# Will this change to a Trainium2 kernel pass its check?

The kernel runs 3 model parts in a row (retnet, t5enc, opt) on the 8 cores of one Trainium2 chip. It is written with Tile and Bass and kept as a source tree under src/, which a build step joins into one file. The check builds it, runs it in the instruction-level simulator with the race detector on, and compares the outputs with a reference. The source before the change passes.

## The change

~~~diff
--- a/src/common/output.py
+++ b/src/common/output.py
@@ -1,7 +1,6 @@
 from concourse import mybir
 from concourse.replica_groups import get_cc_xor_peer_info
-from src.common.costs import EVACUATE
-from src.common.dims import CORES, FS, J, P
+from src.common.dims import CORES, D, FS, J, P
 from src.common.env import BF
 from src.common.evac import copy
 from src.common.transpose import transpose_blocks
@@ -12,36 +11,41 @@
         way = lambda r, arm=arm: get_cc_xor_peer_info(arm.logical - arm.logical % CORES + r, r, node_id_4=arm.node_id_4)
         yield rank, way
 class Results:
-    def __init__(self, env):
-        self.env = env
-    def send(self, index, chunk, rows):
+    def __init__(self, env, fast):
+        self.env, self.fast = env, fast
+    def place(self, index, block):
+        exchange = self.env.exchange
+        if index not in self.fast:
+            return exchange.met[index][block.start : block.stop, :]
+        first, n = block.start % P, block.start // P
+        return exchange.features[1][first : first + block.size, n * D : (n + 1) * D]
+    def send(self, index, chunk, pieces):
         cc, slot = self.env.exchange.cc, self.env.exchange.slots[f"o{index}{chunk.index}"]
-        met = self.env.exchange.met[index]
         for rank, way in arms(self.env):
             to = way(rank)
-            for i, b in enumerate(chunk.blocks):
+            for block, rows in pieces:
                 cc.remote_dma(
-                    met[b.start : b.stop, rank * FS : (rank + 1) * FS], rows(i), remote_sem=slot,
+                    self.place(index, block)[:, rank * FS : (rank + 1) * FS], rows, remote_sem=slot,
                     pid=to.peer_pid, routing_id=to.peer_routing_id, dma_engine_mask=to.peer_dma_mask,
                 )
-    def store(self, index, chunk):
-        env, cc = self.env, self.env.exchange.cc
-        rows = env.exchange.met[index][chunk.start : chunk.stop, :]
+    def store(self, index, chunk, blocks):
+        env, cc, out = self.env, self.env.exchange.cc, self.env.outs[index]
         for rank, way in arms(env):
             if rank == 0:
-                inc = len(chunk.blocks) * sum(way(r).peer_dma_mask.bit_count() for r in range(CORES))
-                cc.wait_inc(env.exchange.slots[f"o{index}{chunk.index}"], inc, acquire=[rows])
-                env.nc.gpsimd.dma_start(out=env.outs[index][chunk.start : chunk.stop, :], in_=rows)
+                inc = len(blocks) * sum(way(r).peer_dma_mask.bit_count() for r in range(CORES))
+                places = [self.place(index, b) for b in blocks]
+                cc.wait_inc(env.exchange.slots[f"o{index}{chunk.index}"], inc, acquire=places)
+                for b, place in zip(blocks, places):
+                    env.nc.gpsimd.dma_start(out=out[b.start : b.stop, :], in_=place)
 def deliver(env, mine, chunk, index, wait):
     env.before_send(60)
-    tiles = []
-    for b in chunk.blocks:
-        tiles.append(env.tile(f"rows_out_{chunk.index}", [P, FS], BF))
-        turned = transpose_blocks(env, "small", [mine[:, j, b.here] for j in range(J)])
-        copy(env, tiles[-1][0 : b.size, :].rearrange("p (j q) -> p j q", q=P), turned)
-        yield 0
-    env.results.send(index, chunk, lambda i: tiles[i][0 : chunk.blocks[i].size, :])
+    blocks = chunk.parts
+    rows = env.tile(f"rows_out_{chunk.index}", [P, len(blocks), FS], BF)
+    for i, b in enumerate(blocks):
+        turned = transpose_blocks(env, "wide", [mine[:, j, b.here] for j in range(J)])
+        copy(env, rows[0 : b.size, i, :].rearrange("p (j q) -> p j q", q=P), turned)
+    yield 0
+    env.results.send(index, chunk, [(b, rows[0 : b.size, i, :]) for i, b in enumerate(blocks)])
     yield wait
-    env.results.store(index, chunk)
-    yield EVACUATE
+    env.results.store(index, chunk, blocks)
 
--- a/src/layout.py
+++ b/src/layout.py
@@ -6,6 +6,7 @@
 from src.t5enc import plan as t5enc
 from src.t5enc.config import EPS as T5_EPS
 LIMIT = 212_800
+FAST = (2,)
 EPSILONS = sorted({RET_EPS, RET_EPS_HEAD, T5_EPS, OPT_EPS})
 _COMMON = [
     ("zeros", 512, 1),
@@ -40,8 +41,8 @@
     ("send_0", 768, 2),
     ("send_1", 768, 2),
     ("send_2", 384, 2),
-    ("rows_out_0", 512, 3),
-    ("rows_out_1", 512, 3),
+    ("rows_out_0", 1536, 1),
+    ("rows_out_1", 1536, 1),
     ("out_0", 1536, 1),
     ("out_1", 1536, 1),
     ("res_0", 3072, 1),
--- a/src/main.py
+++ b/src/main.py
@@ -37,6 +37,6 @@
         env.stream = WeightStream(env, env.arena.pool, layout.LIMIT)
         layout.add_loads(env.stream, ins, lambda: env.t5_done)
         env.vectors = Vectors(env, layout.vectors(ins))
-        env.exchange, env.results = Exchange(env, ctx), Results(env)
+        env.exchange, env.results = Exchange(env, ctx), Results(env, layout.FAST)
         schedule.run(env)
 
--- a/src/opt/layer.py
+++ b/src/opt/layer.py
@@ -60,5 +60,5 @@
             yield from residual.add(env, stream.place, arrivals, stream.x, after, f"opt{i}.b_down")
             if not last:
                 yield from stream.update_mean()
-        yield from output.deliver(env, after, c, 2, 5_000)
+        yield from output.deliver(env, after, c, 2, 4_000)
 
--- a/src/retnet/inputs.py
+++ b/src/retnet/inputs.py
@@ -38,7 +38,7 @@
     out = env.tile(f"res_{chunk.index}", [P, J, chunk.size], F32)
     for i, b in enumerate(chunk.blocks):
         rows = own[:, i, :]
-        turned = transpose_blocks(env, "small", [rows[:, j * P : (j + 1) * P] for j in range(J)])
+        turned = transpose_blocks(env, "wide", [rows[:, j * P : (j + 1) * P] for j in range(J)])
         copy(env, out[:, :, b.here], turned)
     return out
 
--- a/src/retnet/retention.py
+++ b/src/retnet/retention.py
@@ -40,7 +40,7 @@
     yield 3 * EVACUATE
     for i, b in enumerate(blocks):
         gated = norm.gated(i)
-        turned = transpose_blocks(env, "small", [gated[:, e * P : (e + 1) * P] for e in range(config.KV_TILES)])
+        turned = transpose_blocks(env, "wide", [gated[:, e * P : (e + 1) * P] for e in range(config.KV_TILES)])
         copy(env, out[:, :, b.here], turned)
         yield 0
     yield EVACUATE
~~~

## Review

The diff sends rows of output 2 into exchange.features[1] instead of exchange.met[2]. Where are features, met, slots, results and parts defined and used over the whole of src/?

~~~text
$ grep -rnE 'features|\bmet\b|slots|results|\.parts|def parts' src
src/main.py:40:        env.exchange, env.results = Exchange(env, ctx), Results(env)
src/retnet/layer.py:41:            self.res[c] = inputs.own_features(env, c, own[c])
src/retnet/inputs.py:37:def own_features(env, chunk, own):
src/common/output.py:18:        cc, slot = self.env.exchange.cc, self.env.exchange.slots[f"o{index}{chunk.index}"]
src/common/output.py:19:        met = self.env.exchange.met[index]
src/common/output.py:24:                    met[b.start : b.stop, rank * FS : (rank + 1) * FS], rows(i), remote_sem=slot,
src/common/output.py:29:        rows = env.exchange.met[index][chunk.start : chunk.stop, :]
src/common/output.py:33:                cc.wait_inc(env.exchange.slots[f"o{index}{chunk.index}"], inc, acquire=[rows])
src/common/output.py:43:    env.results.send(index, chunk, lambda i: tiles[i][0 : chunk.blocks[i].size, :])
src/common/output.py:45:    env.results.store(index, chunk)
src/common/dims.py:33:    def parts(self):
src/common/env.py:13:        self.consts = self.vectors = self.stream = self.exchange = self.results = None
src/common/exchange.py:16:        self.features = [tile(f"h_{c}", [P, KT * ROW]) for c in range(CHUNKS)]
src/common/exchange.py:17:        self.parts = [tile(f"met_{c}", [P, J, CORES, TOKENS]) for c in range(CHUNKS)]
src/common/exchange.py:20:        self.met = [env.nc.dram_tensor(f"met_{i}", list(out.shape), BF) for i, out in enumerate(env.outs)]
src/common/exchange.py:21:        every = [t[:] for t in (*self.features, *self.parts, *self.rows.values())] + [t[:, :] for t in self.met]
src/common/exchange.py:25:        self.slots = dict(zip(names, self.cc.sems))
src/common/exchange.py:27:        inc = self.cc.remote_dma_broadcast_einops(dst, src, remote_sem=self.slots[slot], **pattern)
src/common/exchange.py:30:        self.cc.wait_inc(self.slots[slot], inc, acquire=[dst])
src/common/exchange.py:33:        return place.cut(self.features[place.buffer][:], KT, place.pad)
src/common/exchange.py:35:        tile = self.parts[place.buffer][:, j, :, :]
src/opt/qkv.py:26:    for b in chunk.parts:
~~~

The grep located features at src/common/exchange.py:16, met at 20, slots at 25, and parts as a property at src/common/dims.py:33. How large is features[1], where is it placed, and which receives go through it?

~~~text
$ cat -n src/common/exchange.py | sed -n '1,70p'
1	from math import prod
2	from src.common.costs import PER_COLUMN, SEND, SOURCE
3	from src.common.dims import CORES, J, KT, P
4	from src.common.env import BF, F32
5	GROUPS = [list(range(CORES))]
6	CHUNKS, SLOTS = 2, 3
7	TOKENS = 384
8	ROW = 388
9	SWAP = "R p S t -> S p R t"
10	GATHER = "R p t -> S p R t"
11	GATHER_ROWS = "R p m t -> S (R p) m t"
12	class Exchange:
13	    def __init__(self, env, ctx):
14	        self.env = env
15	        tile = lambda name, shape, dtype=BF: env.tile(name, shape, dtype)
16	        self.features = [tile(f"h_{c}", [P, KT * ROW]) for c in range(CHUNKS)]
17	        self.parts = [tile(f"met_{c}", [P, J, CORES, TOKENS]) for c in range(CHUNKS)]
18	        self.rows = {f"s{c}": tile(f"stat_rows_{c}", [CORES, TOKENS], F32) for c in range(SLOTS)}
19	        self.rows |= {f"v{c}": tile(f"dev_rows_{c}", [CORES, TOKENS // 2], F32) for c in (0, 2)}
20	        self.met = [env.nc.dram_tensor(f"met_{i}", list(out.shape), BF) for i, out in enumerate(env.outs)]
21	        every = [t[:] for t in (*self.features, *self.parts, *self.rows.values())] + [t[:, :] for t in self.met]
22	        names = [f"{kind}{c}{j}" for c in range(SLOTS) for kind in "hr" for j in range(J)]
23	        names += [*self.rows] + [f"o{i}{c}" for i in range(len(env.outs)) for c in range(CHUNKS)]
24	        self.cc = ctx.enter_context(env.tc.collective(replica_groups=GROUPS, sems=len(names), shared_outs=every))
25	        self.slots = dict(zip(names, self.cc.sems))
26	    def send(self, dst, src, slot, after=SOURCE, **pattern):
27	        inc = self.cc.remote_dma_broadcast_einops(dst, src, remote_sem=self.slots[slot], **pattern)
28	        columns = prod(src.shape[1:]) / (CORES if "rearrange" in pattern else 1)
29	        self.env.fabric = max(self.env.fabric, self.env.now + after) + PER_COLUMN * columns
30	        self.cc.wait_inc(self.slots[slot], inc, acquire=[dst])
31	        return self.env.fabric + SEND
32	    def feature_view(self, place):
33	        return place.cut(self.features[place.buffer][:], KT, place.pad)
34	    def part_view(self, place, j):
35	        tile = self.parts[place.buffer][:, j, :, :]
36	        return place.cut(tile.rearrange("p r t -> p (r t)"), CORES)
37	    def expect(self, time):
38	        self.env.expected.append(time)
39	    def gather(self, place, j, src, after):
40	        dst = self.feature_view(place).rearrange("p (r j) t -> p r j t", j=J)[:, :, j, 0 : place.n]
41	        return self.send(dst, src, f"h{place.slot}{j}", after, repeat=GATHER)
42	    def swap(self, place, j, src):
43	        return self.send(self.part_view(place, j), src, f"r{place.slot}{j}", rearrange=SWAP)
44	    def gather_rows(self, place, src, kind="s"):
45	        m, n = src.shape[1:]
46	        slot = f"{kind}{place.slot}"
47	        dst = self.rows[slot][:, 0 : m * n].rearrange("p (m t) -> p m t", t=n)
48	        self.send(dst, src, slot, repeat=GATHER_ROWS)
49	        return dst
50	class Place:
51	    def __init__(self, chunk, slot, buffer, half=0, pad=0):
52	        self.n, self.slot, self.buffer, self.half, self.pad = chunk.size, slot, buffer, half, pad
53	    def cut(self, flat, groups, pad=0):
54	        row = self.n + pad
55	        at = self.half * groups * row
56	        return flat[:, at : at + groups * row].rearrange("p (k t) -> p k t", t=row)
~~~

The same grep put the parts property of a chunk at src/common/dims.py:33. What blocks does parts give compared with blocks, and what are P, D, FS, J, ROW, KT and CHUNKS?

~~~text
$ cat -n src/common/dims.py | sed -n '1,80p'
1	from dataclasses import dataclass
2	P = 128
3	CORES = 8
4	D = 2048
5	KT = D // P
6	FS = D // CORES
7	J = FS // P
8	BANK = 2048
9	EVERY = ("core_a", "core_b", "hbm")
10	@dataclass(frozen=True)
11	class Block:
12	    start: int
13	    size: int
14	    at: int
15	    @property
16	    def here(self):
17	        return slice(self.at, self.at + self.size)
18	    @property
19	    def stop(self):
20	        return self.start + self.size
21	@dataclass(frozen=True)
22	class Chunk:
23	    index: int
24	    start: int
25	    size: int
26	    @property
27	    def stop(self):
28	        return self.start + self.size
29	    @property
30	    def blocks(self):
31	        return [Block(self.start + at, min(P, self.size - at), at) for at in range(0, self.size, P)]
32	    @property
33	    def parts(self):
34	        cuts = [self.start, *range(self.start // P * P + P, self.stop, P), self.stop]
35	        return [Block(a, b - a, a - self.start) for a, b in zip(cuts, cuts[1:])]
36	def chunks(tokens, size):
37	    return [Chunk(i, i * size, size) for i in range(tokens // size)]
~~~

src/common/exchange.py:16 makes features[1] 16 * 388 = 6208 columns, and dims.py:33-35 cuts parts at multiples of 128. The receive buffer is chosen by Place.buffer (lines 32-33). Which streams build a Place with which buffer, half and pad, and who calls gather, feature_view, deliver and chunks?

~~~text
$ grep -rnE 'Place\(|\.gather\(|feature_view|deliver\(|chunks\(|before_send|buffer|\.expect\(|\.swap\(|"wide"|"small"' src
src/retnet/config.py:3:CHUNKS = chunks(TOKENS, 384)
src/retnet/layer.py:21:        return Place(c, c.index, c.index)
src/retnet/layer.py:24:        env.before_send(0)
src/retnet/layer.py:26:        views = {c: env.exchange.feature_view(self.place(c)) for c in config.CHUNKS}
src/retnet/layer.py:51:        env.before_send(56)
src/retnet/layer.py:56:        env.before_send(12)
src/retnet/layer.py:63:        env.before_send(19)
src/retnet/layer.py:69:        yield from output.deliver(env, out, c, 0, 20_000)
src/retnet/inputs.py:24:            turned = transpose_blocks(env, "wide", [rows[:, q * P : (q + 1) * P] for q in range(k, k + HALF)])
src/retnet/inputs.py:41:        turned = transpose_blocks(env, "small", [rows[:, j * P : (j + 1) * P] for j in range(J)])
src/retnet/tables.py:18:            turned = transpose_blocks(env, "wide", [rows[:, b.start // P, :] for b in c.blocks])
src/retnet/retention.py:43:        turned = transpose_blocks(env, "small", [gated[:, e * P : (e + 1) * P] for e in range(config.KV_TILES)])
src/retnet/qkvg.py:12:        banks.append(env.bank("wide"))
src/common/stats.py:6:    c, bank = env.consts, env.bank("small")
src/common/stats.py:13:    bank, row = env.bank("small"), env.tile("stat_row", [1, 1, chunk.size], F32)
src/common/stats.py:18:    bank = env.bank("small")
src/common/stats.py:43:            bank = env.bank("small")
src/common/output.py:35:def deliver(env, mine, chunk, index, wait):
src/common/output.py:36:    env.before_send(60)
src/common/output.py:40:        turned = transpose_blocks(env, "small", [mine[:, j, b.here] for j in range(J)])
src/common/dims.py:36:def chunks(tokens, size):
src/common/project.py:14:        env.exchange.expect(env.now + CORES * len(moving) * n * PE_COLUMN)
src/common/project.py:17:            env, "wide", weight, moving, range(j, J * CORES, J), n,
src/common/project.py:20:        arrivals.append(env.exchange.swap(place, j, out[:]))
src/common/project.py:21:        env.exchange.expect(arrivals[-1] + EVACUATE)
src/common/project.py:31:    bank = env.bank("wide")
src/common/vectors.py:17:        turned = env.bank("small", [P, 1024], BF)
src/common/env.py:34:    def before_send(self, microseconds):
src/common/exchange.py:32:    def feature_view(self, place):
src/common/exchange.py:33:        return place.cut(self.features[place.buffer][:], KT, place.pad)
src/common/exchange.py:35:        tile = self.parts[place.buffer][:, j, :, :]
src/common/exchange.py:40:        dst = self.feature_view(place).rearrange("p (r j) t -> p r j t", j=J)[:, :, j, 0 : place.n]
src/common/exchange.py:51:    def __init__(self, chunk, slot, buffer, half=0, pad=0):
src/common/exchange.py:52:        self.n, self.slot, self.buffer, self.half, self.pad = chunk.size, slot, buffer, half, pad
src/common/residual.py:11:    return env.exchange.gather(place, j, out[:], GAINED if j < J - 1 else GAINED_LAST)
src/layout.py:65:    "wide": (2, 1, 4),
src/layout.py:72:    "small": (7, 1, 1),
src/opt/norm.py:49:        bank = self.env.bank("small")
src/opt/config.py:3:CHUNKS = chunks(TOKENS, 192)
src/opt/layer.py:15:        h = env.exchange.feature_view(stream.place)
(51 lines in all)
~~~

The pages read so far leave open which layout rules size the tiles of the hunk in src/layout.py. Where do rows_out, h_1 and the PSUM tags stand, and what lies at the same place?

~~~text
$ cat -n src/layout.py | sed -n '1,80p'
1	from src.common.arena import stack
2	from src.opt import plan as opt
3	from src.opt.config import EPS as OPT_EPS
4	from src.retnet import plan as retnet
5	from src.retnet.config import EPS as RET_EPS, EPS_HEAD as RET_EPS_HEAD
6	from src.t5enc import plan as t5enc
7	from src.t5enc.config import EPS as T5_EPS
8	LIMIT = 212_800
9	EPSILONS = sorted({RET_EPS, RET_EPS_HEAD, T5_EPS, OPT_EPS})
10	_COMMON = [
11	    ("zeros", 512, 1),
12	    ("ones", 256, 1),
13	    ("ones32", 512, 1),
14	    ("ident", 256, 1),
15	    ("ident32", 512, 1),
16	    ("flip", 256, 1),
17	    ("flip32", 512, 1),
18	    ("vector_rows", 256, 2),
19	    ("vectors_0", 96, 1),
20	    ("vectors_1", 256, 1),
21	    ("vectors_2", 256, 1),
22	    ("exact_0", 64, 1),
23	    ("exact_1", 128, 1),
24	    ("exact_2", 128, 1),
25	    ("eps", 32, 2),
26	    ("dev_rows_0", 768, 1),
27	    ("dev_rows_2", 768, 1),
28	    ("stat_rows_0", 1536, 1),
29	    ("stat_rows_1", 1536, 1),
30	    ("stat_rows_2", 1536, 1),
31	    ("stat_row", 1536, 2),
32	    ("square_0", 1536, 1),
33	    ("square_1", 1536, 1),
34	    ("column_0", 32, 1),
35	    ("column_1", 32, 1),
36	    ("top", 32, 16),
37	    ("diag", 512, 2),
38	    ("scale_0", 1536, 1),
39	    ("scale_1", 1536, 1),
40	    ("send_0", 768, 2),
41	    ("send_1", 768, 2),
42	    ("send_2", 384, 2),
43	    ("rows_out_0", 512, 3),
44	    ("rows_out_1", 512, 3),
45	    ("out_0", 1536, 1),
46	    ("out_1", 1536, 1),
47	    ("res_0", 3072, 1),
48	    ("res_1", 3072, 1),
49	    ("h_0", 12416, 1),
50	    ("met_0", 12288, 1),
51	]
52	_PARTS = [("part_0", 6144, 1), ("part_1", 6144, 1)]
53	SBUF, _at = stack(0, *_COMMON)
54	_parts, _end = stack(_at, *_PARTS)
55	_early, _early_end = stack(_at, *retnet.EARLY)
56	assert _early_end <= _end
57	_layers = [stack(_end, *areas) for areas in (retnet.AREAS, t5enc.AREAS, opt.AREAS)]
58	assert _layers[2][1] <= stack(_end, *t5enc.BEFORE_OPT)[1]
59	_second, LOW = stack(max(end for _, end in _layers), ("h_1", 12416, 1), ("met_1", 12288, 1))
60	for _areas in (_parts, _early, _second, *(areas for areas, _ in _layers)):
61	    SBUF |= _areas
62	LOW_LATE = _layers[2][1]
63	BANKS = {
64	    "lin": (0, 1, 2),
65	    "wide": (2, 1, 4),
66	    "ret_scores": (2, 1, 2),
67	    "ret_mix": (4, 1, 2),
68	    "t5_scores": (2, 2, 2),
69	    "t5_turn": (6, 1, 2),
70	    "opt_scores": (2, 1, 3),
71	    "opt_turn": (5, 1, 2),
72	    "small": (7, 1, 1),
73	}
74	def add_loads(stream, ins, t5_done):
75	    loads = opt.loads(ins)
76	    stream.add(retnet.loads(ins) + t5enc.loads(ins) + loads[: opt.EARLY], LOW)
77	    for load in loads[opt.EARLY :]:
78	        load.when = t5_done
79	    stream.add(loads[opt.EARLY :], LOW_LATE)
80	def vectors(ins):
~~~

src/layout.py:59 puts h_1 (12416 bytes) and met_1 above the largest layer end; lines 76-79 add late opt loads with the lower bound LOW_LATE, the opt layer end. Can those loads use the bytes of h_1, and what would release them? The grep over Place was cut at 40 lines.

~~~text
$ cat -n src/common/stream.py | sed -n '1,80p'
1	from dataclasses import dataclass
2	from math import prod
3	from typing import Any
4	from concourse import mybir
5	from src.common.costs import OVERDUE, PACE
6	from src.common.env import BF
7	USES = 2
8	MIB = 8192
9	SEMAPHORES = 8
10	@dataclass
11	class Load:
12	    name: str
13	    source: Any
14	    tile: Any = None
15	    at: int = 0
16	    size: int = 0
17	    uses: int = USES
18	    section: Any = None
19	    slow: int = 1
20	    when: Any = staticmethod(lambda: True)
21	    def __post_init__(self):
22	        self.size = 2 * prod(self.source.shape[1:])
23	class WeightStream:
24	    def __init__(self, env, pool, high):
25	        self.env, self.pool, self.high = env, pool, high
26	        self.low, self.lows = high, {}
27	        self.waiting, self.live, self.loads, self.asides = [], [], {}, []
28	        self.next = 0.0
29	        self.done_sems = [env.tc.alloc_semaphore(f"load_{i}") for i in range(SEMAPHORES)]
30	        self.begun = 0
31	    def add(self, loads, low):
32	        for load in loads:
33	            assert load.name not in self.loads, load.name
34	            self.loads[load.name] = load
35	            self.lows[load.name] = low
36	            self.waiting.append(load)
37	    def find(self, load):
38	        low, size = self.lows[load.name], load.size
39	        if not self.live:
40	            return low
41	        head, tail = self.live[0].at, self.live[-1].at + self.live[-1].size
42	        if tail > head:
43	            if tail + size <= self.high:
44	                return tail
45	            return low if low + size <= head else None
46	        return tail if tail + size <= head else None
47	    def start(self, most=None):
48	        while most != 0 and self.issue():
49	            most = most and most - 1
50	    def pace(self):
51	        return self.env.now >= self.next_time() and self.begin_next()
52	    def next_time(self):
53	        env = self.env
54	        time = max(self.next, env.fabric, env.now)
55	        env.expected = sorted(t for t in env.expected if t > env.now - PACE)
56	        for expected in env.expected:
57	            if expected < time + PACE:
58	                time = max(time, expected + PACE)
59	        return min(time, max(self.next + OVERDUE, env.now))
60	    def begin_next(self):
61	        env = self.env
62	        if not (load := self.issue()):
63	            return False
64	        self.next = env.now + PACE * load.slow * load.size / MIB
65	        dep = mybir.DependencyInfo(mybir.DependencyClass.Sync, mybir.DependencyReason.DATA)
66	        env.tc.add_manual_dep(load.section, env.last.ins.name, dep, reason="pace of the loads")
67	        return True
68	    def hurry(self):
69	        return self.begin_next()
70	    def aside(self, load, place, when):
71	        self.asides.append((load, place, when))
72	    def issue(self):
73	        if not self.waiting or not self.waiting[0].when() or (at := self.find(self.waiting[0])) is None:
74	            return self.issue_aside()
75	        load = self.waiting.pop(0)
76	        load.at = at
77	        self.live.append(load)
78	        load.tile = self.pool.tile(list(load.source.shape), BF, name=load.name.replace(".", "_"), offset=at)
79	        return self.begin(load)
80	    def issue_aside(self):
~~~

layout.py:76-79 gates the late loads with t5_done. Where are t5_done, LOW, LOW_LATE, h_1, the opt early count and the opt stream places set, and in which order does the schedule run the streams?

~~~text
$ grep -rnE 't5_done|EARLY|BEFORE_OPT|AREAS|TOKENS =|Place\(|class .*Arena|\.pool|\bBLOCKS\b|def (run|stack|bank|tile|copy|transpose_blocks)' src
src/main.py:31:def tile_stack_retnet_t5enc_opt_kernel(tc, ins, outs):
src/main.py:37:        env.stream = WeightStream(env, env.arena.pool, layout.LIMIT)
src/main.py:38:        layout.add_loads(env.stream, ins, lambda: env.t5_done)
src/retnet/config.py:2:TOKENS = 768
src/retnet/layer.py:21:        return Place(c, c.index, c.index)
src/retnet/tables.py:7:BLOCKS = config.TOKENS // P
src/retnet/tables.py:11:        out.append(env.tile("trig_rows", [P, BLOCKS, P], BF))
src/retnet/mlp.py:8:def run(env, h, scale, place, chunk):
src/retnet/plan.py:17:AREAS = [
src/retnet/plan.py:25:EARLY = [("x_rows", 4096, 3)]
src/retnet/retention.py:25:def run(env, q, keys, values, gate, fade, chunk):
src/retnet/qkvg.py:36:def run(env, h, scale, cos, sin, chunk):
src/schedule.py:7:def run(env):
src/common/transpose.py:3:def transpose_blocks(env, area, blocks):
src/common/arena.py:5:        self.pool, self.base, self.slot, self.count, self.turn = pool, base, slot, count, 0
src/common/arena.py:6:    def tile(self, shape, dtype, name):
src/common/arena.py:13:        return self.pool.tile(list(shape), dtype, name=name, offset=at)
src/common/arena.py:14:class Arena:
src/common/arena.py:16:        self.pool = pool = ctx.enter_context(tc.sbuf_pool(name="arena", bufs=1))
src/common/arena.py:20:    def tile(self, area, shape, dtype, name=None):
src/common/arena.py:22:    def bank(self, area, shape=(P, 512), dtype=mybir.dt.float32, name=None):
src/common/arena.py:27:def stack(base, *rows):
src/common/stream.py:25:        self.env, self.pool, self.high = env, pool, high
src/common/stream.py:78:        load.tile = self.pool.tile(list(load.source.shape), BF, name=load.name.replace(".", "_"), offset=at)
src/common/evac.py:2:def copy(env, out, bank):
src/common/weave.py:15:    def run(self, lines):
src/common/env.py:14:        self.turn, self.in_partial, self.t5_done = 0, False, False
src/common/env.py:21:    def tile(self, area, shape, dtype=BF, name=None):
src/common/env.py:23:    def bank(self, area, shape=(128, 512), dtype=F32, name=None):
src/common/linear.py:9:def tiles_by_feature(env, area, weight, moving, tiles, width, evacuate):
src/common/linear.py:17:def tiles_by_token(env, area, tokens, weight, width, blocks, evacuate):
src/common/attention.py:28:def run(env, plan, chunk, finish):
src/common/exchange.py:7:TOKENS = 384
src/layout.py:55:_early, _early_end = stack(_at, *retnet.EARLY)
src/layout.py:57:_layers = [stack(_end, *areas) for areas in (retnet.AREAS, t5enc.AREAS, opt.AREAS)]
src/layout.py:58:assert _layers[2][1] <= stack(_end, *t5enc.BEFORE_OPT)[1]
src/layout.py:74:def add_loads(stream, ins, t5_done):
src/layout.py:76:    stream.add(retnet.loads(ins) + t5enc.loads(ins) + loads[: opt.EARLY], LOW)
src/layout.py:77:    for load in loads[opt.EARLY :]:
src/layout.py:78:        load.when = t5_done
(59 lines in all)
~~~

src/common/stream.py:37-46 lets a late load wrap to LOW_LATE, and lines 76-78 of that file place it by offset in the same pool; src/common/arena.py is not yet read. The list was cut and did not show the order of the streams. When does src/schedule.py set t5_done, and which streams overlap the end of opt?

~~~text
$ cat -n src/schedule.py | sed -n '1,60p'
1	from src.common.weave import Weaver
2	from src.opt import layer as opt
3	from src.opt.config import CHUNKS as OPT_CHUNKS
4	from src.retnet import layer as retnet
5	from src.retnet.config import CHUNKS
6	from src.t5enc import layer as t5enc
7	def run(env):
8	    first = retnet.Layer(env)
9	    second = t5enc.Layer(env, lambda: len(first.mixed) == len(CHUNKS))
10	    third = opt.Layers(env)
11	    made = {}
12	    def line(layer, c, key, after, make):
13	        if after:
14	            yield lambda: after in made and (layer is not third or len(second.attended) == len(CHUNKS))
15	        yield from make(layer, made.get(after), lambda out: made.__setitem__(key, out))
16	    one = [line(first, c, (0, c), None, lambda l, _, give, c=c: l.line(c, give)) for c in CHUNKS]
17	    two = [line(second, c, (1, c), (0, c), lambda l, x, give, c=c: l.line(c, x, give)) for c in CHUNKS]
18	    start = (1, CHUNKS[0])
19	    three = [line(third, c, None, start, lambda l, x, _, c=c: l.line(c, x)) for c in OPT_CHUNKS]
20	    named = lambda name, lines: [(f"{name} {i}", one) for i, one in enumerate(lines)]
21	    lines = [("inputs", first.inputs()), *named("opt", three), *named("retnet", one), *named("t5enc", two)]
22	    Weaver(env, env.stream).run(lines)
~~~

src/schedule.py:14-22 starts opt lines after the key of t5enc chunk 0 is made, while t5enc chunk 1 may run, but it sets no t5_done. Which late loads does the opt plan hold, how large are they and the opt areas, and how many are EARLY?

~~~text
$ cat -n src/opt/plan.py | sed -n '1,70p'
1	from src.common.arena import Shared
2	from src.common.weights import by_columns, by_rows, rows
3	from src.opt import config
4	def _line(c):
5	    return [
6	        (f"opt_q_{c}", 768, 1),
7	        (f"opt_mixT_{c}", 768, 1),
8	        (f"opt_hid_{c}", 3072, 1),
9	        (f"opt_mean_{c}", 768, 1),
10	        (f"opt_centred_{c}", 1536, 1),
11	        (f"opt_out_{c}", 768, 1),
12	        (f"opt_res_{c}", 1536, 1),
13	    ]
14	AREAS = [
15	    *_line(0),
16	    *_line(1),
17	    ("opt_k", 1536, 2),
18	    ("opt_val", 1536, 2),
19	    ("opt_exp", 768, 4),
20	    ("opt_turned", 2304, 2),
21	    ("opt_mask", 512, 1),
22	    Shared([("opt_pre", 768, 3)], [("opt_mask32", 1024, 1)]),
23	    ("opt_folded", 32, 3),
24	]
25	UP_PIECES = [256] * 4
26	EARLY = 4
27	def loads(ins):
28	    out = []
29	    for i in range(config.LAYERS):
30	        w = {k.removeprefix("opt_w_"): v[i] for k, v in ins.items() if k.startswith("opt_w_")}
31	        for name in ("q", "k", "v"):
32	            out += by_columns(f"opt{i}.{name}", w[name], [256])
33	        out += by_rows(f"opt{i}.o", w["o"], 2)
34	        out += by_columns(f"opt{i}.up", w["up"], UP_PIECES)
35	        out += by_rows(f"opt{i}.down", w["down"], 2)
36	    return out
37	def vectors(ins):
38	    layers = range(config.LAYERS)
39	    group = lambda *names: [([f"opt{i}.{n}" for i in layers], rows(ins[f"opt_{n}"], "l (k p) -> (l k) p")) for n in names]
40	    return group("g_a", "b_q", "b_k", "b_v", "b_o", "g_m", "b_up", "b_down"), group("b_a", "b_m")
~~~

The sizes printed put LOW_LATE at 74400 + 35168 = 109568; src/layout.py:58-59 puts h_1 at or above it, so late loads may lie on h_1; the weight sizes were not shown. How does lib/concourse treat a tile whose bytes a later tile takes, and the shared_outs of a collective?

~~~text
$ grep -rnE 'shared_outs|[Uu]se.after.(free|release)|already (been )?(released|freed)|(released|freed|stale|overwritten|evicted) tile|tile .*(released|was freed)|older tile|overlapping tile' lib/concourse
(library or docs, not printed)
~~~

The grep showed no rule for a tile placed over another. What do the docs say of pool tiles with an offset, their release, and a use that follows a later tile on the same bytes?

~~~text
$ grep -rnE 'offset=|[Rr]elease|overlap|deadlock|stale|DeadlockError|same (bytes|memory|slot)' docs
(library or docs, not printed)
~~~

The docs grep pointed to docs/SKILL.md:167, which offers placed tiles for tiles never live together; its cut line gives no rule for a late use. What do lines of lib/concourse/tile.py on placed offsets and releases say about a use of a tile after a later one took its bytes?

~~~text
$ grep -rnE 'offset=.*(tile|pool)|(tile|bytes|placed).*offset=|at an offset|placed tile|placed at|over(lap|lies).*tile|tile.*overlap|release.*(overlap|use|implicit|older|last)|(used|access|read).*(after|released)' lib/concourse/tile.py
(library or docs, not printed)
~~~

The lib grep pointed to lib/concourse/tile.py:763, 1503 and 1768 and did not show what happens to a late use of an overlaid tile; that stays open, as do t5_done and the bytes taken in h_1. Does the check report a cycle of tile waits for h_1 and the opt weights?

## Verdict

1. The change sends output 2 to exchange.features[1], the tile h_1 (exchange.py:16), instead of the DRAM tensor met_2 (exchange.py:20). No SBUF tile could share the bytes of met_2.
2. Size closes: h_1 has 16 * 388 = 6208 columns. An opt chunk of 192 tokens, cut at multiples of 128 (dims.py:33-35, opt/config.py:3), ends at most in the third group, 3 * 2048 = 6144. rows_out keeps its bytes, 3 * 512 = 1536.
3. Slots close on names: exchange.py:23 gives each output and chunk its own o slot; sends and wait count the same parts.
4. Heaviest risk: layout.py:76-79 lets late opt loads begin at LOW_LATE, the end of the opt areas, once t5_done holds, and layout.py:58-59 puts h_1 at or above that. stream.py:37-46 wraps to this bound and line 78 places weights by offset. Nothing in the diff moves the bound, so later weights likely take h_1 before deliver uses it.
5. The new weight tile would wait for the last use of h_1, while that use, the store of output 2, follows the last opt layer, which needs the weights. That is likely a cycle. The library's release rule was not found, so a bad read stays possible.
6. Open: PSUM "small" (bank 7) became "wide" (banks 2-5), shared with other areas; the arena was not read. A peer still reading weights in h_1 is open too.

Forecast: deadlock.

## The check

~~~text
tile_stack_retnet_t5enc_opt.py: 48 modules, 1747 lines
E   concourse.bass_interp.DeadlockException: Deadlock detected!
E   Tile opt0_up_2_7797 (needed by I-17435, InstRemoteWaitInc from src/common/stream.py:91) is waiting for a slot of tag 'offset=117760 bytes=8192 bufs=1 align_bytes=32' of pool 'arena' (bufs=1); live tiles on the bytes of that tag's free slots: h_1_120.
E   If tiles on the same bytes must be live at the same time, give one of them other bytes, for example with offset= or a larger ring window.
Core 0 deadlocked waiting for tile slot opt0_up_2_7797 (space=SB, bytes=1048576, tag=Some("offset=117760 bytes=8192 bufs=1 align_bytes=32_arena_95")) in I-17435
(cores stuck: [0]; every core's waits and its program are in check.log)
1 failed
~~~

## Finding the cause

The check answered the last question: opt0_up_2 at offset 117760 waits for bytes of h_1, a live tile, so the late weights do take h_1. Which receive buffer do the opt streams use, and how do they end?

~~~text
$ cat -n src/opt/layer.py | sed -n '1,64p'
1	from src.common import heads, output, project, residual
2	from src.common.dims import J, P
3	from src.common.env import BF, F32
4	from src.common.exchange import Place
5	from src.common.weave import until
6	from src.opt import attention, config, mlp, norm, qkv
7	from src.opt.mask import Mask
8	class Layers:
9	    def __init__(self, env):
10	        self.env, self.mask, self.attended = env, None, 0
11	        self.keys, self.values, self.made = [], [], [0] * len(config.CHUNKS)
12	        self.folded = {}
13	    def norm(self, i, which, tiles, stream, c):
14	        env, key = self.env, (i, which)
15	        h = env.exchange.feature_view(stream.place)
16	        if c.index == 0:
17	            self.folded[key] = norm.Folded(env, env.vectors.exact_columns(f"opt{i}.b_{which}", 16), tiles)
18	            self.folded[key].put(h, c.size)
19	        centred = env.tile(f"opt_centred_{c.index}", [P, J, c.size], F32)
20	        for j in range(J):
21	            stream.centre(j, centred)
22	            if j < J - 1:
23	                stream.send(j, f"opt{i}.g_{which}", centred)
24	        scale = yield from residual.send_squares(env, stream.place, centred[:], config.EPS, c, "v")
25	        yield until(env, stream.send(J - 1, f"opt{i}.g_{which}", centred))
26	        return h, scale
27	    def attend(self, i, h, scale, stream, c):
28	        env, folded = self.env, self.folded[i, "a"]
29	        if c.index == 0:
30	            self.keys.append(env.tile("opt_k", [P, heads.TILES, config.TOKENS], BF))
31	            self.values.append(heads.value_tile(env, "opt_val", config.TOKENS // P))
32	        k, val = self.keys[i], self.values[i]
33	        env.before_send(18)
34	        q = yield from qkv.run(env, i, h, folded, scale, k, val, c)
35	        self.made[c.index] += 1
36	        yield lambda: self.attended == 2 * i + c.index
37	        mix = yield from attention.run(env, folded, self.mask, q, k, val, c)
38	        self.attended += 1
39	        moving = [mix[:, j, :] for j in range(mix.shape[1])]
40	        sums = stream.part_sums(f"opt{i}.b_o")
41	        return (yield from project.partial(env, f"opt{i}.o", moving, 2, stream.place, c, sums))
42	    def line(self, c, before):
43	        env = self.env
44	        self.mask = self.mask or Mask(env)
45	        stream = norm.Stream(env, before, Place(c, 2 * c.index, 0, c.index, pad=2), c)
46	        yield from stream.first_mean()
47	        for i in range(config.LAYERS):
48	            yield lambda: c.index == 0 or self.made[0] > i
49	            h, scale = yield from self.norm(i, "a", qkv.TILES, stream, c)
50	            arrivals = yield from self.attend(i, h, scale, stream, c)
51	            yield from residual.add(env, stream.place, arrivals, stream.x, stream.x, f"opt{i}.b_o")
52	            yield from stream.update_mean()
53	            h, scale = yield from self.norm(i, "m", config.HIDDEN_TILES, stream, c)
54	            sums = stream.part_sums(f"opt{i}.b_down")
55	            last = i + 1 == config.LAYERS
56	            sums = None if last else sums
57	            env.before_send(19)
58	            arrivals = yield from mlp.run(env, i, h, self.folded[i, "m"], scale, sums, stream.place, c)
59	            after = env.tile(f"opt_out_{c.index}", [P, J, c.size], BF) if last else stream.x
60	            yield from residual.add(env, stream.place, arrivals, stream.x, after, f"opt{i}.b_down")
61	            if not last:
62	                yield from stream.update_mean()
63	        yield from output.deliver(env, after, c, 2, 4_000)
~~~

The deadlock text names h_1 alone as the live tile below opt0_up_2. Where does t5_done become true, and do LOW, LOW_LATE, h_1 or the SBUF table have other readers over src?

~~~text
$ grep -rnE 't5_done|LOW|"h_1"|\bSBUF\b|layout\.' src
src/main.py:33:        env = Env(tc, ctx, ins, outs, layout.SBUF, layout.BANKS)
src/main.py:36:        env.consts.epsilons(env, layout.EPSILONS)
src/main.py:37:        env.stream = WeightStream(env, env.arena.pool, layout.LIMIT)
src/main.py:38:        layout.add_loads(env.stream, ins, lambda: env.t5_done)
src/main.py:39:        env.vectors = Vectors(env, layout.vectors(ins))
src/main.py:40:        env.exchange, env.results = Exchange(env, ctx), Results(env, layout.FAST)
src/common/env.py:14:        self.turn, self.in_partial, self.t5_done = 0, False, False
src/layout.py:54:SBUF, _at = stack(0, *_COMMON)
src/layout.py:60:_second, LOW = stack(max(end for _, end in _layers), ("h_1", 12416, 1), ("met_1", 12288, 1))
src/layout.py:62:    SBUF |= _areas
src/layout.py:63:LOW_LATE = _layers[2][1]
src/layout.py:75:def add_loads(stream, ins, t5_done):
src/layout.py:77:    stream.add(retnet.loads(ins) + t5enc.loads(ins) + loads[: opt.EARLY], LOW)
src/layout.py:79:        load.when = t5_done
src/layout.py:80:    stream.add(loads[opt.EARLY :], LOW_LATE)
src/t5enc/layer.py:29:        env.t5_done = self.left == 0
~~~

The weight pool shrinks if h_1 is kept below it. What sizes do the t5enc areas have, whose part BEFORE_OPT bounds the opt areas in the assertion at src/layout.py:59?

~~~text
$ cat -n src/t5enc/plan.py | sed -n '1,60p'
1	from src.common.weights import by_columns, by_rows, rows
2	def _line(c):
3	    return [(f"t5_q_{c}", 1536, 1), (f"t5_k_{c}", 1536, 1), (f"t5_val_{c}", 1536, 1), (f"t5_mixT_{c}", 1536, 1)]
4	BEFORE_OPT = [("t5_bias", 2816, 4), *_line(0), *_line(1), ("t5_exp", 1536, 3), ("t5_turned", 9216, 1)]
5	AREAS = [*BEFORE_OPT, ("t5_hid_0", 3840, 1), ("t5_hid_1", 3840, 1), ("t5_pre", 1536, 3)]
6	GATE_PIECES = [128] * 5
7	def loads(ins):
8	    w = {k.removeprefix("t5enc_w_"): v for k, v in ins.items() if k.startswith("t5enc_w_")}
9	    out = []
10	    for name in ("q", "k", "v"):
11	        out += by_columns(f"t5.{name}", w[name], [256])
12	    out += by_rows("t5.o", w["o"], 2)
13	    gate, up = by_columns("t5.gate", w["gate"], GATE_PIECES), by_columns("t5.up", w["up"], GATE_PIECES)
14	    for pair in zip(gate, up):
15	        out += pair
16	    return out + by_rows("t5.down", w["down"], 1)
17	def vectors(ins):
18	    return [(["t5.g_a"], rows(ins["t5enc_g_a"])), (["t5.g_m"], rows(ins["t5enc_g_m"]))]
~~~

The weight sections wait for room through find. How does the stream retire loads and force a load that a reader needs, when the late pool is smaller?

~~~text
$ cat -n src/common/stream.py | sed -n '72,140p'
72	    def issue(self):
73	        if not self.waiting or not self.waiting[0].when() or (at := self.find(self.waiting[0])) is None:
74	            return self.issue_aside()
75	        load = self.waiting.pop(0)
76	        load.at = at
77	        self.live.append(load)
78	        load.tile = self.pool.tile(list(load.source.shape), BF, name=load.name.replace(".", "_"), offset=at)
79	        return self.begin(load)
80	    def issue_aside(self):
81	        for entry in self.asides:
82	            load, place, when = entry
83	            if when():
84	                self.asides.remove(entry)
85	                load.tile = place()
86	                return self.begin(load)
87	        return None
88	    def begin(self, load):
89	        env, done = self.env, self.done_sems[self.begun % len(self.done_sems)]
90	        self.begun += 1
91	        with env.tc.tile_critical(name="load", done={(done, 16): [load.tile]}) as load.section:
92	            env.nc.sync.dma_start(out=load.tile[:], in_=load.source).then_inc(done, 16)
93	        return load
94	    def get(self, name):
95	        tile = self.loads[name].tile
96	        assert tile is not None, f"{name} is not loaded yet: a load before it is still in use"
97	        return tile
98	    def wait(self, names):
99	        ready = lambda: all(self.loads[n].tile is not None for n in names)
100	        if not ready():
101	            ready.__doc__ = f"loads {names}"
102	            yield ready
103	    def done(self, *names):
104	        for name in names:
105	            self.loads[name].uses -= 1
106	        while self.live and self.live[0].uses == 0:
107	            self.live.pop(0)
~~~

src/common/stream.py:103-107 showed that a load leaves the head of the live list after its uses. src/opt/layer.py:45 uses buffer 0 in halves, so in opt only the delivery of output 2 (line 63) uses h_1. Does the kernel pass once h_1 lies below the bound of the late loads?

The message names opt0_up_2, 8192 bytes at offset 117760, which waits for h_1. src/t5enc/plan.py:4-5 sums to 49664 bytes of areas, so line 60 of src/layout.py puts h_1 no lower than 74400 + 49664 = 124064, within the bytes 117760 to 125952 if it lies there. Before the change nothing used h_1 after t5enc, so src/layout.py:63 and 80 could give its bytes to the late opt loads from LOW_LATE = 109568 upward. The new line in Results.place, src/common/output.py, uses exchange.features[1] for output 2. This last use follows the opt layers, whose opt0_up_2 waits for the release of h_1: each waits on the other. FAST = (2,) in src/layout.py set it off.

~~~diff
--- a/src/layout.py
+++ b/src/layout.py
@@ -48,6 +48,7 @@
     ("res_0", 3072, 1),
     ("res_1", 3072, 1),
     ("h_0", 12416, 1),
+    ("h_1", 12416, 1),
     ("met_0", 12288, 1),
 ]
 _PARTS = [("part_0", 6144, 1), ("part_1", 6144, 1)]
@@ -57,7 +58,7 @@
 assert _early_end <= _end
 _layers = [stack(_end, *areas) for areas in (retnet.AREAS, t5enc.AREAS, opt.AREAS)]
 assert _layers[2][1] <= stack(_end, *t5enc.BEFORE_OPT)[1]
-_second, LOW = stack(max(end for _, end in _layers), ("h_1", 12416, 1), ("met_1", 12288, 1))
+_second, LOW = stack(max(end for _, end in _layers), ("met_1", 12288, 1))
 for _areas in (_parts, _early, _second, *(areas for areas, _ in _layers)):
     SBUF |= _areas
 LOW_LATE = _layers[2][1]
~~~

The build should get past opt0_up_2, since h_1 then lies below every layer area and below LOW_LATE, while LOW stays the same. The late pool shrinks from 103232 to 90816 bytes, likely enough. The kernel likely passes; the order between cores on h_1 and the PSUM tags are the remaining doubts.

~~~text
tile_stack_retnet_t5enc_opt.py: 48 modules, 1748 lines
Relative error of output 0 in the simulator: 4.507e-03
Relative error of output 1 in the simulator: 6.092e-03
Relative error of output 2 in the simulator: 7.601e-03
1 passed
~~~

The fix was run again with one part left out at a time (lines of the changed kernel):
- src/layout.py:51: needed; without it: E   KeyError: 'h_1'
- src/layout.py:60: needed; without it: E   concourse.bass_interp.DeadlockException: Deadlock detected!

## Why

Results.place in src/common/output.py makes output 2 use exchange.features[1], the tile h_1, after the last opt layer. In src/layout.py, h_1 stood above the layer areas, while late opt loads could be placed from LOW_LATE upward. At the build, Tile's scheduler reported a deadlock: opt0_up_2, 8192 bytes at offset 117760, waited for a slot on whose bytes h_1 was live, and the last use of h_1 follows the layers that need this weight. With h_1 next to h_0, below LOW_LATE, the kernel passed; with the edit of the upper stack left out, a deadlock came again.

In these runs, a use of h_1 after the opt layers failed while late opt weights could be placed on its bytes, and held once h_1 lay below LOW_LATE; the source before the change passed with output 2 in met_2.

Read before the verdict: src/common/exchange.py:1-70, src/common/dims.py:1-80, src/layout.py:1-80, src/common/stream.py:1-80, src/schedule.py:1-60, src/opt/plan.py:1-70.
